# Will this change to a Trainium2 kernel pass its check?

The kernel runs 3 model parts in a row (sana, mpt1b, qwenmoe) on the 8 cores of one Trainium2 chip. It is written with Tile and Bass and kept as a source tree under src/, which a build step joins into one file. The check builds it, runs it in the instruction-level simulator with the race detector on, and compares the outputs with a reference. The source before the change passes.

## The change

~~~diff
--- a/src/schedule.py
+++ b/src/schedule.py
@@ -17,13 +17,12 @@
     load(loads.heads(kn, "kv", (0, 4, 8, 12, 17)))
     load([ln1.load(kn, 2), ln1.load(kn, 3)])
     load(loads.heads(kn, "q", (0, 8, 17)))
-    xs = [ln1.normal(kn, s) for s in range(2)]
+    xs = [ln1.normal(kn, 0)]
     vectors.turn(kn, "ln1_vec", kn["vec_rows"])
     for prepare in (ln1.bias_rows, qkv.prepare):
         prepare(kn)
-    later = []
-    between = [lambda: later.append(ln1.normal(kn, 2)), lambda: later.append(ln1.normal(kn, 3))]
-    qkv.keys_values(kn, (0, 1), [((0, 1), xs, (("act", "dve"), ("act",)))], between)
+    xs.append(ln1.normal(kn, 1))
+    qkv.keys_values(kn, (0,), [((0,), xs[:1], (("act",),))], [lambda: xs.append(ln1.normal(kn, 2))])
     load(oproj.residual_loads(kn))
     load(loads.output(kn))
     load(up.vector_loads(kn))
@@ -32,7 +31,8 @@
     for prepare in (state.prepare, mix.prepare, down.prepare, keys.prepare, attend.prepare, kn.const.attention):
         prepare(kn)
     load(norms.gain_loads(kn) + attend.slope_loads(kn))
-    qkv.keys_values(kn, (2, 3), [((2, 3), later, (("act", "dve"),))])
+    qkv.keys_values(kn, (1, 2), [((1, 2), xs[1:3], (("act",),))], [lambda: xs.append(ln1.normal(kn, 3))])
+    qkv.keys_values(kn, (3,), [((3,), xs[3:], (("act", "dve"),))])
 def sana(kn):
     drip = kn.stream.drip
     kn.stream.later(mpt_loads.qkv(kn))
@@ -89,28 +89,31 @@
     kn.stream.later(late + q_loads.qkv(kn))
     qk = {0: mpt_qkv.finish(kn, 0, accs[0])}
     attend.slope_rows(kn)
-    for s in range(3):
-        if s < 2:
-            accs[s + 1] = mpt_qkv.begin(kn, s + 1)
-        mpt_qkv.turn_qk(kn, s, qk[s])
-        ps[s] = [attend.scores(kn, s, h) for h in range(2)]
-        if s == 0:
-            oproj.project_out(kn, 3)
-        if s == 1:
-            up.send_normal(kn, 3, up.scaled(kn, 3))
-        if s < 2:
-            qk[s + 1] = mpt_qkv.finish(kn, s + 1, accs[s + 1])
-            attend.send_mix(kn, s, ps[s])
+    oproj.project_out(kn, 3)
+    accs[1] = mpt_qkv.begin(kn, 1)
+    mpt_qkv.turn_qk(kn, 0, qk[0])
+    ps[0] = [attend.scores(kn, 0, h) for h in range(2)]
+    up.send_normal(kn, 3, up.scaled(kn, 3))
+    qk[1] = mpt_qkv.finish(kn, 1, accs[1])
+    attend.send_mix(kn, 0, ps[0])
+    accs[2] = mpt_qkv.begin(kn, 2)
+    mpt_qkv.turn_qk(kn, 1, qk[1])
+    ps[1] = [attend.scores(kn, 1, h) for h in range(2)]
+    hidden = up.up(kn, 3)
+    qk[2] = mpt_qkv.finish(kn, 2, accs[2])
+    attend.send_mix(kn, 1, ps[1])
+    mpt_qkv.turn_qk(kn, 2, qk[2])
+    ps[2] = [attend.scores(kn, 2, h) for h in range(2)]
     mpt_oproj.project(kn, 0)
     attend.send_mix(kn, 2, ps[2])
+    up.send_hidden(kn, 3, hidden)
     for s in range(1, 3):
         mpt_oproj.project(kn, s)
-    hidden = up.up(kn, 3)
     for s in range(3):
         norms.send_normal(kn, "m_h2", s, norms.second(kn, s))
     hs = {0: mpt_mlp.up(kn, 0)}
     kn.stream.drip("m_up", 0, count=4)
-    up.send_hidden(kn, 3, hidden)
+    down.down(kn, 3)
     hs[1] = mpt_mlp.up(kn, 1)
     kn.stream.load(keys.load(kn, i) for i in range(4))
     kn.stream.load(q_loads.small(kn))
@@ -118,7 +121,6 @@
     mpt_mlp.turn_hidden(kn, 0, hs[0])
     mpt_mlp.down(kn, 0)
     mpt_mlp.turn_hidden(kn, 1, hs[1])
-    down.down(kn, 3)
     kn.ex.settle(1)
     for _ in range(4):
         keys.turn(kn, *next(turn_keys))
~~~

## Review

The change reorders calls in src/schedule.py for layer-one normalisation, keys and values, and the sample-3 tail, with the engine names passed to keys_values as nested tuples. Which files make up src/, so that the definitions can be opened?

~~~text
$ wc -l src/*
    1 src/NAME
  206 src/build.py
   22 src/common/arena.py
   14 src/common/base.py
   23 src/common/columns.py
   39 src/common/consts.py
   26 src/common/evac.py
   29 src/common/exchange.py
   17 src/common/kernel.py
   20 src/common/late_mean.py
    6 src/common/matmul.py
   19 src/common/norm.py
    4 src/common/order.py
   20 src/common/pipeline.py
   22 src/common/rank0.py
   16 src/common/rows.py
    9 src/common/softmax.py
   10 src/common/split.py
   45 src/common/stream.py
   11 src/common/transpose.py
   16 src/common/vectors.py
   32 src/main.py
   28 src/memory.py
   40 src/mpt1b/attend.py
    8 src/mpt1b/config.py
   23 src/mpt1b/loads.py
   37 src/mpt1b/mlp.py
   25 src/mpt1b/norms.py
   14 src/mpt1b/oproj.py
   26 src/mpt1b/out.py
   11 src/mpt1b/plan.py
   35 src/mpt1b/qkv.py
   47 src/qwenmoe/attend.py
   10 src/qwenmoe/config.py
   18 src/qwenmoe/keys.py
   22 src/qwenmoe/loads.py
   20 src/qwenmoe/norm.py
   24 src/qwenmoe/oproj.py
    6 src/qwenmoe/plan.py
   29 src/qwenmoe/qkv.py
   22 src/qwenmoe/scratch.py
   15 src/sana/config.py
   24 src/sana/down.py
   37 src/sana/ln1.py
   41 src/sana/loads.py
   33 src/sana/mix.py
   21 src/sana/oproj.py
   12 src/sana/plan.py
    7 src/sana/project.py
   39 src/sana/qkv.py
   23 src/sana/state.py
   35 src/sana/up.py
  162 src/schedule.py
 1501 total
~~~

The listing showed 1501 lines with src/sana/qkv.py, src/sana/ln1.py and src/memory.py among them. How does keys_values use the groups of samples, the engine tuples and the between list?

~~~text
$ cat -n src/sana/qkv.py | sed -n '1,39p'
1	from src.common.base import BF16, F32, P
2	from src.common.columns import turn
3	from src.common.matmul import accumulate
4	from src.common.rows import Padded
5	from src.sana import ln1
6	from src.sana.config import COLS, HW, KT
7	def prepare(kn):
8	    kn.keep("sana_k", [P, 4, HW], BF16)
9	    kn.keep("sana_v", [P, 4, HW], BF16)
10	def prepare_rows(kn):
11	    kn.kept["rows"] = Padded(kn, "rows", COLS, 5)
12	def k_rows(k):
13	    return P if k < KT - 1 else 65
14	def operands(kn, s, ks):
15	    return [kn["g1"][0 : k_rows(k), s, k, :] for k in ks]
16	def weights(kn, name, ks):
17	    return [kn[f"sana_w{name}"][k][0 : k_rows(k)] for k in ks]
18	def keys_values(kn, slots, turns, between=()):
19	    accs = [[kn.psum("acc", [P, HW], F32) for _ in range(2)] for _ in slots]
20	    for i, ks in enumerate(ln1.CHUNKS):
21	        for c in (0, 1) if i == 0 else (i + 1,):
22	            for one, xs, engines in turns if c < len(ln1.CHUNKS) else ():
23	                ln1.turn(kn, ln1.CHUNKS[c], one, xs, engines[min(c // 2, len(engines) - 1)])
24	        for s, (pk, pv) in zip(slots, accs):
25	            outs = [(pk[:], weights(kn, "k", ks)), (pv[:], weights(kn, "v", ks))]
26	            accumulate(kn, operands(kn, s, ks), outs, first=i == 0, last=ks[-1] == KT - 1)
27	        for step in between[i : i + 1]:
28	            step()
29	    for s, (pk, pv) in zip(slots, accs):
30	        kn.evac.relu(kn["sana_k"][:, s, :], pk[:], "act")
31	        kn.evac.copy(kn["sana_v"][:, s, :], pv[:], "dve")
32	def queries(kn, s):
33	    pq, ks = kn.psum("acc", [P, HW], F32), range(KT)
34	    kn.kept["event", "q", s] = accumulate(kn, operands(kn, s, ks), [(pq[:], weights(kn, "q", ks))])
35	    q = kn["rows"].next()
36	    kn.evac.relu(q[:, 0:HW], pq[:], "act")
37	    return q
38	def turn_queries(kn, q):
39	    return turn(kn, q, "sana_qt", 3, "dve")
~~~

The file listing named src/memory.py with 28 lines, and the change alters lifetimes of several tiles. Where are the SBUF and PSUM regions placed, and which tensors share them?

~~~text
$ cat -n src/memory.py | sed -n '1,28p'
1	from src.mpt1b.plan import PLACES as MPT1B
2	from src.qwenmoe.plan import PLACES as QWENMOE
3	from src.sana.plan import PLACES as SANA
4	REGIONS = {
5	    "g0": 20480,
6	    "g1": 20480,
7	    "x": 17920,
8	    "kt": 16384,
9	    "st": 2624,
10	    "r1": 32768,
11	    "r2": 32768,
12	    "r3": 24576,
13	    "r4": 8192,
14	    "con": 3872,
15	    "a": 8192,
16	    "b": 11264,
17	    "c": 10560,
18	    "d": 2688,
19	}
20	COMMON = {
21	    "g0": ("g0", 0, 1), "g1": ("g1", 0, 1), "x": ("x", 0, 1), "stats": ("st", 0, 1),
22	    "ident": ("con", 0, 1), "block": ("con", 256, 1), "causal": ("con", 512, 1),
23	    "vec_rows": ("con", 768, 1), "ln1_vec": ("con", 1024, 1), "ln_stats": ("con", 1184, 2),
24	    "sum16": ("con", 1440, 1), "odd16": ("con", 1472, 1), "ones": ("con", 1504, 1), "half": ("con", 1536, 1),
25	    "stat_out": ("con", 1568, 6), "mean_var": ("con", 1760, 4), "rstd": ("con", 1888, 2),
26	}
27	PLACES = COMMON | SANA | MPT1B | QWENMOE
28	BANKS = {"acc": (0, 4), "tp": (4, 2), "aux": (6, 2)}
~~~

The file listing named src/sana/ln1.py with 37 lines, and the change moves ln1.normal for samples 1, 2 and 3. Which tiles does ln1.normal allocate, and on which engines does it run?

~~~text
$ cat -n src/sana/ln1.py | sed -n '1,37p'
1	from src.common import norm, vectors
2	from src.common.base import ALU, BF16, F32, P
3	from src.common.stream import piece
4	from src.sana.config import D, EPS, KT, SLOTS
5	PARTS, PART = 5, 448
6	CHUNKS = tuple(range(k, min(k + 4, KT)) for k in range(0, KT, 4))
7	def load(kn, s):
8	    t = kn["x", s]
9	    return piece(t, (t[:], kn.ins["sana_x"][SLOTS[s] : SLOTS[s] + P, :]))
10	def vector_loads(kn):
11	    def rows(v):
12	        return [v[0 : 17 * P].rearrange("(k p) -> k p", p=P), v[17 * P : D]]
13	    return vectors.loads(kn, "vec_rows", rows(kn.ins["sana_g_a"]) + rows(kn.ins["sana_b_a"]))
14	def bias_rows(kn):
15	    for p in (64, 96):
16	        kn.nc.gpsimd.memset(kn["g1"][p : p + 1, :, KT - 1, :], 1.0)
17	def normal(kn, s):
18	    nc, x = kn.nc, kn["x", s]
19	    st = kn.tile("ln_stats", [P, PARTS, 6], F32)
20	    for i in range(PARTS):
21	        nc.vector.bn_stats(out=st[:, i, :], in_=x[:, i * PART : (i + 1) * PART])
22	    mv, r = norm.moments(kn, st[:].rearrange("p a b -> p (a b)")), kn.tile("rstd", [P, 1], F32)
23	    norm.rstd(kn, r[:], mv[:, 1:2], EPS)
24	    xn = kn.tile("xn", [P, D], BF16)
25	    nc.vector.tensor_scalar(out=xn[:], in0=x[:], scalar1=mv[:, 0:1], scalar2=r[:], op0=ALU.subtract, op1=ALU.mult)
26	    return xn
27	def turn(kn, chunk, slots, xs, engines):
28	    nc, vec, dst = kn.nc, kn["ln1_vec"], kn["g1"]
29	    ps = kn.psum("tp", [P, len(chunk), len(slots), P], BF16)
30	    for k in chunk:
31	        n = min(P, D - k * P)
32	        for j, xn in enumerate(xs):
33	            nc.tensor.transpose(out=ps[0:n, k - chunk[0], j, :], in_=xn[:, k * P : k * P + n], identity=kn.const.ident[:])
34	    for i, k in enumerate(chunk):
35	        n = min(P, D - k * P)
36	        at = dst[0:n, slots[0] : slots[-1] + 1, k, :]
37	        kn.evac.affine(at, ps[0:n, i, :, :], vec[0:n, k : k + 1], vec[0:n, KT + k : KT + k + 1], engines[i % len(engines)])
~~~

The lines showed that memory.py fixes regions and PSUM banks (acc has 4, tp 2, aux 2), and that normal allocates ln_stats, rstd and xn. Where is xn placed and with how many buffers?

~~~text
$ cat -n src/sana/plan.py | sed -n '1,12p'
1	W = 280 * 18 * 2
2	QKV = 288 * 18 * 2
3	PLACES = {
4	    "sana_wk": ("r1", 0, 1), "sana_wv": ("r1", QKV, 1), "sana_wq": ("r1", 2 * QKV, 1),
5	    "sana_wo": ("r2", 0, 1), "sana_wup": ("r2", W, 1), "sana_wdown": ("r2", 2 * W, 1),
6	    "sana_k": ("b", 0, 1), "sana_v": ("b", 2304, 1), "cols": ("kt", 8832, 5),
7	    "sana_qt": ("b", 5120, 2), "state": ("b", 6656, 1), "key_sum": ("b", 7424, 1), "den": ("b", 7456, 2), "scaled": ("kt", 7680, 1),
8	    "xn": ("c", 0, 2), "res": ("c", 0, 1), "x3": ("c", 4480, 1),
9	    "rows0": ("c", 6720, 1), "rows1": ("c", 7488, 1), "rows2": ("c", 8256, 1), "rows3": ("c", 9024, 1), "rows4": ("c", 9792, 1),
10	    "mix3": ("a", 0, 1), "by_core": ("b", 8640, 1), "keep_last": ("b", 8672, 1), "sana_g_m": ("d", 0, 1), "g_m_col": ("con", 3712, 1), "b_m_col": ("con", 3776, 1),
11	    "up_g": ("kt", 13952, 1), "up_b": ("kt", 15072, 1), "x_own": ("kt", 0, 1), "b_o": ("kt", 2240, 1),
12	}
~~~

src/memory.py gives a size for each region and, for each place, a region, an offset and a buffer count; src/common/arena.py with 22 lines was listed. How are tiles and psum tiles built from places?

~~~text
$ cat -n src/common/arena.py | sed -n '1,22p'
1	import concourse.bass as bass
2	from src.common.base import width
3	BANK = 2048
4	class Arena:
5	    def __init__(self, tc, stack, regions, places, banks):
6	        self.start, at = {}, 0
7	        for name, size in regions.items():
8	            self.start[name], at = (at, size), at + size
9	        self.places, self.banks = places, banks
10	        self.sbuf = stack.enter_context(tc.sbuf_pool(name="arena", bufs=1))
11	        self.bank = stack.enter_context(tc.tile_pool(name="banks", bufs=1, space=bass.MemoryType.PSUM))
12	    def tile(self, name, shape, dtype, part=None, at=0):
13	        region, offset, bufs = self.places[name]
14	        start, size = self.start[region]
15	        slot = -(-width(shape, dtype) // 32) * 32
16	        assert offset + at + bufs * slot <= size, f"{name}: {offset + at} + {bufs} x {slot} bytes in {region} of {size}"
17	        tag = name if part is None else f"{name}_{part}"
18	        return self.sbuf.tile(shape, dtype, name=tag, tag=tag, bufs=bufs, offset=start + offset + at)
19	    def psum(self, tag, shape, dtype):
20	        first, bufs = self.banks[tag]
21	        assert width(shape, dtype) <= BANK, f"{tag}: {shape} is more than a bank"
22	        return self.bank.tile(shape, dtype, name=tag, tag=tag, bufs=bufs, offset=first * BANK)
~~~

The tail of the change moves up.up, up.send_hidden and up.scaled for sample 3, and src/sana/up.py with 35 lines was listed. Which tiles, banks and exchange keys do these functions use?

~~~text
$ cat -n src/sana/up.py | sed -n '1,35p'
1	from src.common import late_mean
2	from src.common.base import ACTF, ALU, BF16, F32, P
3	from src.common.columns import send, turn
4	from src.common.rows import spread_own
5	from src.common.split import TAIL
6	from src.sana.config import COLS, EPS, HID_P
7	from src.sana.project import project
8	def vector_loads(kn):
9	    g = kn.keep("sana_g_m", [P, COLS], BF16)
10	    out = [(g, spread_own(kn, g, kn.ins["sana_g_m"]))]
11	    for key in ("g_m", "b_m"):
12	        v = kn.ins[f"sana_{key}"]
13	        main, tail = v[0:2048].rearrange("(p k) -> p k", k=16), v[2048:].rearrange("(q a) -> q a", a=2)
14	        out.append(late_mean.column_loads(kn, f"{key}_col", [(P, 0, main), (96, 16, tail)]))
15	    return out
16	def sums(kn, of):
17	    vec, out = kn[f"{of}_m_col"], kn.keep(f"up_{of}", [P, COLS], F32)
18	    if of == "b":
19	        kn.nc.vector.memset(vec[96:97, 17:18], 1.0)
20	    late_mean.times(kn, out[:], vec, [P] * 16 + [96, 96 + (of == "b")], kn["sana_wup"], "act")
21	def scaled(kn, s):
22	    h = kn["rows"].next()
23	    kn.nc.vector.tensor_tensor(out=h[:, 0:COLS], in0=kn["res", s][:], in1=kn["sana_g_m"][:], op=ALU.mult)
24	    return h
25	def send_normal(kn, s, h):
26	    send(kn, ("h2", s), kn["g1"][:, s], turn(kn, h, "cols", 3, "act", ways=2), tail=TAIL, spread=16)
27	def up(kn, s):
28	    acc = project(kn, "up", kn["g1"], kn["sana_wup"], s, [P] * 16 + [96, 96])
29	    (mean, r), t, h = late_mean.moments(kn, "x2", s, EPS), kn.tile("scaled", [P, COLS], F32), kn["rows"].next()
30	    late_mean.without_mean(kn, t[:], acc[:], mean, kn["up_g"][:])
31	    kn.nc.vector.scalar_tensor_tensor(out=t[:], in0=t[:], scalar=r, in1=kn["up_b"][:], op0=ALU.mult, op1=ALU.add)
32	    kn.nc.scalar.activation(out=h[:, 0:COLS], in_=t[:], func=ACTF.Gelu_apprx_tanh)
33	    return h
34	def send_hidden(kn, s, h):
35	    send(kn, ("hid", s), kn["g0"][:, s], turn(kn, h[:, 0:COLS], "cols", 4, "dve", ways=4), spread=HID_P // 8)
~~~

The change moves down.down for sample 3 ahead of mpt_mlp.up for sample 1, and src/sana/down.py with 24 lines was listed. Which tiles, weights and banks does down.down use?

~~~text
$ cat -n src/sana/down.py | sed -n '1,24p'
1	from src.common import norm, rank0
2	from src.common.base import ALU, BF16, P
3	from src.sana.config import COLS, HID_KT, HID_P, SLOTS
4	from src.sana.project import project
5	def prepare(kn):
6	    kn.keep("x3", [P, 4, COLS], BF16)
7	    kn.nc.gpsimd.memset(kn["g0"][96:P, :, HID_KT - 1, :], 1.0)
8	def down(kn, s):
9	    acc = project(kn, "down", kn["g0"], kn["sana_wdown"], s, [HID_P] * (HID_KT - 1) + [HID_P + 1])
10	    x3 = kn["x3"][:, s, :]
11	    kn.nc.vector.tensor_tensor(out=x3, in0=kn["res", s][:], in1=acc[:], op=ALU.add)
12	    if s < 3:
13	        norm.send_stats(kn, ("x3", s), x3[:, 0:256])
14	def send_rows(kn, slots):
15	    parts, done = [], []
16	    for s in slots:
17	        rows, x3 = kn["y0"][SLOTS[s] : SLOTS[s] + P, :], kn["x3"][:, s, :]
18	        parts.append((lambda r, rows=rows: rows[:, 256 * r : 256 * r + 256], x3[:, 0:256]))
19	        parts.append((lambda r, rows=rows: rows[:, 2048 + 24 * r : 2072 + 24 * r], x3[:, 256:COLS]))
20	        done.append(rows)
21	    rank0.send(kn, parts, done)
22	def store(kn, s):
23	    at = slice(SLOTS[s], SLOTS[s] + P)
24	    kn.nc.sync.dma_start(out=kn.outs[0][at, :], in_=kn["y0"][at, :], cond=kn.pid < 1)
~~~

The plan places xn at offset 0 of region c with 2 buffers, and x3 at offset 4480 of the same region; down.prepare keeps x3 in head while the change allocates the third later xn after it. The lines of arena.py hand an explicit offset to each sbuf_pool tile, and the plan has places taken twice. Which lines of the docs define overlap, release and the wait for a slot?

~~~text
$ grep -rnE 'overlap|def sbuf_pool|fixed.?offset|offset: |release_after|waits? for .*release' docs
(library or docs, not printed)
~~~

The listing named src/mpt1b/qkv.py with 35 lines, with begin and finish, whose accumulators share the acc banks. What do begin, finish and turn_qk hold, and on which banks?

~~~text
$ cat -n src/mpt1b/qkv.py | sed -n '1,35p'
1	from src.common import late_mean, transpose
2	from src.common.base import ALU, BF16, F32, P
3	from src.common.matmul import accumulate
4	from src.mpt1b.config import COLS, EPS, HEADS, KT, SCALE, SLOTS
5	def prepare(kn):
6	    kn.keep("m_v", [P, SLOTS, COLS], BF16)
7	    kn.keep("m_kt", [P, HEADS, SLOTS * P], BF16)
8	def begin(kn, s):
9	    accs = [kn.psum("acc", [P, COLS], F32) for _ in range(3)]
10	    kn.kept["event", "m_begin", s] = multiply(kn, s, accs, range(KT // 2))
11	    return accs
12	def multiply(kn, s, accs, ks):
13	    weights = [[kn[f"mpt1b_{n}"][k] for k in ks] for n in "qkv"]
14	    outs = [(a[:], w) for a, w in zip(accs, weights)]
15	    return accumulate(kn, [kn["g1"][:, s, k, :] for k in ks], outs, first=ks[0] == 0, last=ks[-1] == KT - 1)
16	def finish(kn, s, accs):
17	    kn.kept["event", "m_qkv", s] = multiply(kn, s, accs, range(KT // 2, KT))
18	    mean, r = late_mean.moments(kn, "x3", s, EPS)
19	    qk, rq = kn.tile("m_qk", [P, 2 * COLS], BF16), kn.tile("rstd", [P, 1], F32)
20	    kn.nc.vector.tensor_scalar(out=rq[:], in0=r, scalar1=SCALE, scalar2=None, op0=ALU.mult)
21	    outs = (qk[:, 0:COLS], rq[:]), (qk[:, COLS:], r), (kn["m_v"][:, s, :], r)
22	    for i, (out, by) in enumerate(outs):
23	        t = kn.tile("m_free", [P, COLS], F32)
24	        late_mean.without_mean(kn, t[:], accs[i][:], mean, kn["qkv_g"][:, i, :])
25	        kn.evac.scale(out, t[:], by, "act")
26	    return qk
27	def sums(kn, of):
28	    if of == "q":
29	        kn.keep("qkv_g", [P, 3, COLS], F32)
30	    late_mean.times(kn, kn["qkv_g"][:, "qkv".index(of), :], kn["g_a_col"], [P] * KT, kn[f"mpt1b_{of}"], "act")
31	def turn_qk(kn, s, qk):
32	    ps = transpose.blocks(kn, qk, 4)
33	    qt = kn.keep("m_qt", [P, HEADS, P], BF16, slot=s)
34	    kn.evac.copy(qt[:], ps[:, 0:2, :], "dve")
35	    kn.evac.copy(kn["m_kt"][:, :, s * P : (s + 1) * P], ps[:, 2:4, :], "dve")
~~~

The file src/sana/project.py of 7 lines is used by up and down. Which psum tag does it take?

~~~text
$ cat -n src/sana/project.py | sed -n '1,7p'
1	from src.common.base import F32, P
2	from src.common.matmul import accumulate
3	from src.sana.config import COLS
4	def project(kn, name, buf, w, s, rows):
5	    acc = kn.psum("acc", [P, COLS], F32)
6	    kn.kept["event", name, s] = accumulate(kn, [buf[0:n, s, k, :] for k, n in enumerate(rows)], [(acc[:], [w[k][0:n] for k, n in enumerate(rows)])])
7	    return acc
~~~

The open hazard is x3 allocated before xn3 is. The docs search pointed to 02-tile.md:281. Does that page attach the wait to the write or to the allocation?

~~~text
$ cat -n docs/trainium-docs/programming-models/02-tile.md | sed -n '276,290p'
(library or docs, not printed)
~~~

Within a pool, 02-tile.md:281 attaches the wait to the write that reuses bytes of a preceding tile, so x3, written in src/sana/down.py:11, likely does not hold back the later xn3. Among what is left unread are src/common/evac.py, src/mpt1b/norms.py and the prepare bodies in state, mix and keys. Does the changed kernel pass the check?

## Verdict

1. The change turns sample 0 alone, then 1 and 2, then 3, and moves project_out, up, send_hidden and down of sample 3 earlier.
2. The risk that weighs most is xn: two slots (plan.py:8). xn2 waits for xn0's last transposes and xn3 for xn1's, both issued later. DVE stands at that wait, but the remaining turns evacuate on act alone, as engine 1 of the old tuple did from chunk 2. No cycle was found.
3. x3 (plan.py:8, offset 4480) is now allocated before xn3, over its bytes. Within a pool, 02-tile.md:281 puts the wait on the write; x3 is written in down.py:11, after head.
4. acc has four banks: begin holds three until finish, and up(3) takes the fourth. The keys_values calls take 2, 4 and 2, freed by an act relu and a dve copy per sample at the end of each call.
5. Open, weighed small: the unread prepare bodies and norms.py.

Forecast: passes.

## The check

~~~text
tile_stack_sana_mpt1b_qwenmoe.py: 51 modules, 1349 lines
Relative error of output 0 in the simulator: 2.703e-03
Relative error of output 1 in the simulator: 4.012e-03
Relative error of output 2 in the simulator: 4.909e-03
1 passed
~~~

## What the pass rests on

The changed kernel passed, with relative errors of 2.703e-03, 4.012e-03 and 4.909e-03. The safety likely rests on the act-only evacuation of the turns in src/schedule.py's first keys_values call, while normal(2) waits on the vector engine for the slot of xn0. What happens when the vector engine gets every second of these evacuations?

xn has two slots, so xn2's write on the vector engine waits for xn0's last transposes. The act-only tuple keeps the later evacuations off that engine. With "dve" back, chunk 2's evacuation by vector stands behind that write; chunk 4's transpose needs chunk 2's tp bank, since tp has two, and xn0's last use is that transpose. The cycle xn2 write, chunk 4 transpose, chunk 2 evacuation likely makes the Tile scheduler refuse the build as a deadlock.

~~~diff
--- a/src/schedule.py
+++ b/src/schedule.py
@@ -22,7 +22,7 @@
     for prepare in (ln1.bias_rows, qkv.prepare):
         prepare(kn)
     xs.append(ln1.normal(kn, 1))
-    qkv.keys_values(kn, (0,), [((0,), xs[:1], (("act",),))], [lambda: xs.append(ln1.normal(kn, 2))])
+    qkv.keys_values(kn, (0,), [((0,), xs[:1], (("act", "dve"),))], [lambda: xs.append(ln1.normal(kn, 2))])
     load(oproj.residual_loads(kn))
     load(loads.output(kn))
     load(up.vector_loads(kn))
~~~

The build should stop with a deadlock of Tile's scheduler about tile slots or releases, likely naming the vector write of xn in normal(2) and a tp transpose; the 8 cores should not run.

~~~text
tile_stack_sana_mpt1b_qwenmoe.py: 51 modules, 1349 lines
E   concourse.bass_interp.DeadlockException: Deadlock detected!
E   Tile xn_264 (needed by I-265, InstTensorScalarPtr from src/sana/ln1.py:25) is waiting for a slot of tag 'xn' (without tag= or offset=, a tile's tag is its name) of pool 'arena' (bufs=2); all of that tag's slots are held by xn_202, xn_223.
E   If the tiles on a line above must be live at the same time, raise bufs= for their tag or give some of them another tag.
E   If tiles on the same bytes must be live at the same time, give one of them other bytes, for example with offset= or a larger ring window.
Core 0 deadlocked waiting for tile slot xn_264 (space=SB, bytes=573440, tag=Some("xn_arena_95")) in I-265
(cores stuck: [0]; every core's waits and its program are in check.log)
1 failed
~~~

## Why

In src/sana/plan.py, xn has two slots, so normal(2) in the first keys_values call of src/schedule.py needs the slot of sample 0's xn while chunks 2 to 4 are still to be turned. The tuple ("act",) keeps their evacuations off the vector engine, where that xn write waits. With ("act", "dve") as the sole edit, Tile's scheduler stopped the build: xn_264 waited at src/sana/ln1.py:25, with both slots held by xn_202 and xn_223. That run does not isolate whether the cycle closes through the two tp banks or through chunk 2's matmuls, issued before chunk 4's turn in src/sana/qkv.py, and does not test the sample-3 tail.

In these versions, act-only evacuation of the turns left in the same keys_values call after a slot-reusing normal passed, and sharing those in the first call with dve deadlocked.

Read before the verdict: src/sana/qkv.py:1-39, src/memory.py:1-28, src/sana/ln1.py:1-37, src/sana/plan.py:1-12, src/common/arena.py:1-22, src/sana/up.py:1-35, src/sana/down.py:1-24, src/mpt1b/qkv.py:1-35, src/sana/project.py:1-7, docs/trainium-docs/programming-models/02-tile.md:276-290.
